# Will this change to a Trainium2 kernel pass its check?

The kernel runs 3 model parts in a row (eva02, sana, gemma270) on the 8 cores of one Trainium2 chip. It is written with Tile and Bass and kept as a source tree under src/, which a build step joins into one file. The check builds it, runs it in the instruction-level simulator with the race detector on, and compares the outputs with a reference. The source before the change passes.

## The change

~~~diff
--- a/src/common/arena.py
+++ b/src/common/arena.py
@@ -1,7 +1,7 @@
 from concourse import mybir
 F32, BF16 = mybir.dt.float32, mybir.dt.bfloat16
 SLOT, SLOTS = 7168, 14
-SIZES = {"consts": 5120, "rows": 5120, "cache": 34816, "land": 19200, "work": 48128, "ring": SLOTS * SLOT}
+SIZES = {"consts": 5696, "rows": 5120, "cache": 34816, "land": 19200, "work": 47552, "ring": SLOTS * SLOT}
 REGIONS, TOTAL = {}, 0
 for _name, _size in SIZES.items():
     REGIONS[_name] = (TOTAL, _size)
--- a/src/common/env.py
+++ b/src/common/env.py
@@ -10,13 +10,14 @@
         self.tc, self.arena, self.ins, self.nc = tc, arena, ins, tc.nc
         self.lanes, self.stream, self.consts = Lanes(tc), Stream(tc, arena), Consts(tc, arena)
         e, s, g = (lambda n: ins["eva02_" + n]), (lambda n: ins["sana_" + n]), (lambda n: ins["gemma270_" + n])
-        self.vec_a = Vectors(tc, arena, "vec_a", 1856, [("e_" + n, e(n)) for n in ("g_a", "b_a", "g_m", "b_m", "g_hid", "b_hid", "b_q", "b_k", "b_v")]
+        self.vec_n = Vectors(tc, arena, "vec_n", 3392, [("e_" + n, e(n)) for n in ("g_a", "b_a")])
+        self.vec_a = Vectors(tc, arena, "vec_a", 1856, [("e_" + n, e(n)) for n in ("g_m", "b_m", "g_hid", "b_hid", "b_q", "b_k", "b_v")]
                              + [("g_" + n, g(n)) for n in ("g_a", "g_a2", "g_m", "g_m2", "g_qn", "g_kn")] + [("g_" + n, g(n)[0, :]) for n in ("cos", "sin")])
         self.vec_b = Vectors(tc, arena, "vec_b", 2624, [("s_" + n, s(n)) for n in ("g_a", "b_a", "g_m", "b_m", "b_q", "b_mup")])
         self.rows = RowBias(tc, arena, "rows", "rows", 0, 2496, [
             ("e_b_down", 0, 0, e("b_down")), ("s_b_mdown", 0, 1344, s("b_mdown")), ("e_b_up", 32, 0, e("b_up")), ("s_b_v", 32, 1344, s("b_v")),
             ("e_b_o", 64, 0, e("b_o")), ("s_b_o", 64, 1344, s("b_o")), ("e_b_gate", 96, 0, e("b_gate")), ("s_b_k", 96, 1344, s("b_k"))])
-        self.sems, self.norms = {}, {n: scratch(arena, n, 3392 + 256 * i) for i, n in enumerate(NORMS)}
+        self.sems, self.norms = {}, {n: scratch(arena, n, 4160 + 256 * i) for i, n in enumerate(NORMS)}
     def sem(self, name):
         if name not in self.sems:
             self.sems[name] = self.tc.alloc_semaphore(name)
--- a/src/common/stream.py
+++ b/src/common/stream.py
@@ -8,9 +8,15 @@
         self.filled = [tc.alloc_semaphore(f"filled{i}") for i in range(SLOTS)]
         self.level = [0] * SLOTS
         self.slots = [arena.place(f"slot{i}", [128, SLOT // 2], BF16, "ring", i * SLOT) for i in range(SLOTS)]
+        self.fences = {}
         self.loads, self.issued, self.taken, self.credit, self.target = [], 0, 0, {}, {}
     def add(self, loads):
         self.loads += loads
+    def fence(self, name):
+        self.fences[name] = len(self.loads)
+    def lift(self, name, s, lane, count):
+        del self.fences[name]
+        self.pump(s, after=(lane, count))
     def slot(self, n):
         return self.slots[n % SLOTS]
     def view(self, n):
@@ -26,7 +32,7 @@
     def pump(self, s, upto=None, after=None):
         if after:
             self.nc.sync.wait_ge(after[0].sem, after[1])
-        while self.issued < min(upto or len(self.loads), len(self.loads)):
+        while self.issued < min([upto or len(self.loads), len(self.loads), *self.fences.values()]):
             n = self.issued
             if n >= SLOTS:
                 if n - SLOTS not in self.credit:
--- a/src/common/vectors.py
+++ b/src/common/vectors.py
@@ -11,8 +11,7 @@
         self.landed, self.total = tc.alloc_semaphore(name), 0
     def load(self, s, queue, clear):
         if clear:
-            n = s.dve.sig(self.nc.vector.memset(self.rows[:], 0.0))
-            queue.wait_ge(s.dve.sem, n)
+            queue.wait_ge(s.dve.sem, s.dve.sig(self.nc.vector.memset(self.rows[:], 0.0)))
         s.uses(self.rows)
         for key, vec in self.entries:
             at, full = self.col[key], vec.shape[0] // 128
@@ -24,7 +23,7 @@
                 self.total += 16
     def transpose(self, s, ident, ready, bank):
         s.pe.wait_dma(self.landed, self.total)
-        s.pe.wait(s.dve, ready)
+        s.pe.wait(s.dve, max(ready, s.dve.n))
         ps = self.arena.bank16(bank)[:, 0:self.n]
         n = s.pe.sig(self.nc.tensor.transpose(ps, self.rows[0:self.n, :], ident[0:self.n, 0:self.n]))
         s.dve.wait(s.pe, n)
--- a/src/eva02/attention.py
+++ b/src/eva02/attention.py
@@ -8,9 +8,10 @@
     warm = lambda bank, n: spin(env.nc, s, env.arena, bank, env.consts.ident, t["raw"][:, K, 0:512], n, [])
     for u in ((K, 0), (K, 1), (Q, 0)):
         pr.matmuls(u, range(4))
-    for u in ((K, 0), (K, 1), (Q, 0)):
-        pr.finish(u, range(4, 8))
+    pr.finish((K, 0), range(4, 8))
+    pr.finish((K, 1), range(4, 8))
     pr.turn((K, 0))
+    pr.finish((Q, 0), range(4, 8))
     pr.turn((K, 1))
     env.stream.pump(s, 14, after=(s.pe, pr.last))
     pr.matmuls((V, 0), range(4))
@@ -41,22 +42,17 @@
     mx.read[3] = [pr.read["val", 0]]
     s.pe.wait(*pr.turned[Q, 1])
     mx.prepare(0)
+    rows = mx.rows(0, 6)
     mix.open(0, mx.read[0] + mx.read[1])
     warm(7, 3)
-    rows = mx.rows(0, 6)
-    warm(7, 4)
     s.pe.wait(*pr.read["val", 1])
     def between(r):
         mx.unit(4 + r // 2, r % 2, 3)
-        if r < 2:
-            warm(4, 2)
     end = mix.chunk(0, 2, rows, between)
     mx.prepare(1)
-    s.pe.wait(*mix.s_read[0][0])
-    warm(0, 4)
+    rows = mx.rows(1, 6)
     mix.open(1, [])
-    rows = mx.rows(1, 6)
-    warm(7, 4)
+    warm(7, 3)
     mix.divide(0, 2, end, on_act=False)
     end = mix.chunk(1, 3, rows, between=lambda r: warm(7, 2) if r < 2 else None)
     for i in range(2):
--- a/src/eva02/hidden.py
+++ b/src/eva02/hidden.py
@@ -1,5 +1,6 @@
 from src.common.ops import ADD, FN, MULT, SUB
 from src.common.turn import Turner
+from src.common.warm import spin
 def scalars(env, s, t):
     nc, m = env.nc, (env.norms["e_h"], env.norms["e_p"])
     s.dve.sig(nc.vector.tensor_copy(t["stat_all"][:, 0], t["stat"][:]))
@@ -30,6 +31,7 @@
 def down_partner(env, s, t):
     nc, ar = env.nc, env.arena
     m, ready = scalars(env, s, t)
+    spin(nc, s, ar, 6, env.consts.ident, t["h2T"][:].rearrange("p a b -> p (a b)")[:, 0:512], 14, [])
     par = turned(env, s, t, 1, m[1], ready[1], [4, 5], [], (s.act, s.dve))
     par.pair(0)
     par.pair(1)
@@ -38,6 +40,8 @@
     for k in range(11):
         if k % 3 == 0:
             loads.append(env.stream.take(s))
+            if k == 0:
+                env.stream.lift("stats", s, s.pe, s.pe.n)
         if k % 2 == 0 and k // 2 + 2 < 6:
             par.pair(k // 2 + 2)
         elif k % 2:
@@ -52,7 +56,7 @@
     s.hold(s.act, s.act.sig(nc.scalar.copy(t["part_out"][:, 0:512], ar.bank(0))), t["part_out"], ar.pairs[0])
     s.dve.wait(s.pe, last[1])
     s.hold(s.dve, s.dve.sig(nc.vector.tensor_copy(t["part_out"][:, 512:1024], ar.bank(1))), t["part_out"], ar.pairs[0])
-    s.uses(t["hid"], t["hidT"], env.consts.half, env.vec_a.cols, *ar.pairs[2:])
+    s.uses(t["h2T"], t["hid"], t["hidT"], env.consts.half, env.vec_a.cols, *ar.pairs[2:])
     return loads
 def down_own(env, s, t, loads):
     last = {}
--- a/src/eva02/mlp_in.py
+++ b/src/eva02/mlp_in.py
@@ -28,9 +28,9 @@
     nc, ar, xh, v, pair = env.nc, env.arena, t["xh"], env.vec_a, env.arena.pairs[0]
     q = [norm.apply(xh[:, i * 256:i * 256 + 256], pair[:, i * 256:i * 256 + 256]) for i in range(4)]
     tiles = [(xh[:, k * 128:k * 128 + 128], q[k // 2], v("e_g_m", k), v("e_b_m", k), t["h2T"][:, k, :]) for k in range(8)]
-    got = Turner(nc, s, ar, env.consts.ident, tiles, [2, 3], lanes=(s.act, s.dve)).all()
-    for x in got[-1], got[-3]:
-        s.hold(*x, t["h2T"], ar.pairs[1])
+    got = Turner(nc, s, ar, env.consts.ident, tiles, [2, 3, 6, 7], lanes=(s.act, s.dve)).all()
+    for i, x in enumerate(got[1::2]):
+        s.hold(*x, t["h2T"], ar.pairs[(1, 1, 3, 3)[i]])
     s.act.wait(*q[3])
     a = s.act.sig(nc.scalar.copy(t["x2"][:], pair[:, :]))
     s.hold(s.act, a, pair, t["x2"])
--- a/src/eva02/own_norm.py
+++ b/src/eva02/own_norm.py
@@ -3,28 +3,30 @@
 from src.common.warm import spin
 def run(env, s, t, g):
     nc, c, x, xh = env.nc, env.consts, t["x_own"], t["xh"]
+    nc.scalar.preload_act_table_set("abs_reciprocal_sqrt_and_small")
     nc.sync.dma_start(out=x[:], in_=g("x")[:, :]).then_inc(env.sem("x_own"), 16)
+    env.vec_n.load(s, nc.scalar, False)
     c.load(nc.scalar)
-    env.vec_a.load(s, nc.scalar, True)
+    for i, n in enumerate(("cos", "sin")):
+        nc.scalar.dma_start(out=t["angles"][:, i], in_=g(n)[:, :].rearrange("(t p) c -> p t c", p=128)).then_inc(env.sem("angles"), 16)
     env.stream.pump(s, 1)
-    for i, n in enumerate(("cos", "sin")):
-        nc.sync.dma_start(out=t["angles"][:, i], in_=g(n)[:, :].rearrange("(t p) c -> p t c", p=128)).then_inc(env.sem("angles"), 16)
-    env.vec_b.load(s, nc.scalar, True)
-    env.rows.load(nc.scalar)
-    nc.scalar.preload_act_table_set("abs_reciprocal_sqrt_and_small")
+    env.vec_a.load(s, nc.sync, True)
+    env.vec_b.load(s, nc.sync, True)
+    env.rows.load(nc.sync)
     ready = c.make(s)
     norm = RowNorm(env, s, "e_a", 1e-6)
     s.dve.wait_dma(env.sem("x_own"), 16)
     norm.chunk(x[:, 0:512])
     norm.chunk(x[:, 512:1024])
     norm.finish()
-    v = env.vec_a
+    v = env.vec_n
     v.transpose(s, c.ident, ready, 7)
     s.act.wait(s.dve, v.ready)
     s.dve.wait(s.dve, v.ready)
+    before = [(s.dve, s.dve.n)]
     quarters = [norm.apply(xh[:, i * 256:i * 256 + 256], x[:, i * 256:i * 256 + 256]) for i in range(4)]
     tiles = [(xh[:, k * 128:k * 128 + 128], quarters[k // 2], v("e_g_a", k), v("e_b_a", k), (t["hT_a"], t["hT_b"])[k // 4][:, k % 4, :]) for k in range(8)]
-    got = Turner(nc, s, env.arena, c.ident, tiles, [0, 1, 2, 3], lanes=(s.act, s.dve)).all()
+    got = Turner(nc, s, env.arena, c.ident, tiles, [0, 1, 2, 3], before, lanes=(s.act, s.dve)).all()
     for k in (1, 3, 5, 7):
         s.hold(*got[k], (t["hT_a"], t["hT_b"])[k // 4])
     s.uses(x, xh, t["angles"], env.rows.tile, *(env.arena.pairs[i] for i in (0, 1, 3)))
@@ -35,7 +37,8 @@
     for i in range(2):
         for h in range(2):
             n = s.pool.sig(nc.gpsimd.tensor_copy(ex[:, i, :, h], t["angles"][:, i].unsqueeze(3).to_broadcast([128, 8, 32, 2])))
-    spin(nc, s, ar, 6, c.ident, c.half[:].rearrange("p a b -> p (a b)"), 8, [])
+    spin(nc, s, ar, 6, c.ident, c.half[:].rearrange("p a b -> p (a b)"), 10, [])
+    env.vec_a.transpose(s, c.ident, 0, 7)
     env.vec_b.transpose(s, c.ident, 0, 7)
     s.pe.wait(s.pool, n)
     for i in range(2):
@@ -45,6 +48,6 @@
         s.act.wait(s.pe, p)
         a = s.act.sig(nc.scalar.copy(t["trig"][:, i], ar.bank16(4 + i)))
     nc.scalar.preload_act_table_set("natural_log_exp_and_others")
-    spin(nc, s, ar, 6, c.ident, t["expand"][:, 0, 0:512], 24, [])
+    spin(nc, s, ar, 6, c.ident, t["expand"][:, 0, 0:512], 30, [])
     s.uses(t["expand"], t["angles"], t["trig"], c.half, ar.pairs[2], ar.pairs[3])
 
--- a/src/eva02/plan.py
+++ b/src/eva02/plan.py
@@ -9,7 +9,7 @@
     "probs": ([128, 6, 2, 512], BF16, "work", 23552),
     "recip": ([128, 512], F32, "work", 35840),
     "x_own": ([128, 1024], BF16, "work", 39936),
-    "xh": ([128, 1024], BF16, "work", 41984),
+    "xh": ([128, 1024], BF16, "work", 37888),
     "hT_a": ([128, 4, 128], BF16, "work", 44032),
     "hT_b": ([128, 4, 128], BF16, "work", 45056),
     "x2": ([128, 1024], F32, "work", 0),
--- a/src/gemma270/mlp.py
+++ b/src/gemma270/mlp.py
@@ -1,4 +1,4 @@
-from src.common.ops import ADD, FN, MULT, X
+from src.common.ops import ADD, FN, MULT
 from src.gemma270.project import bc
 from src.gemma270.rms import rstd, scale
 def norm(env, s, t):
@@ -45,11 +45,16 @@
     return s.dve.sig(nc.vector.tensor_copy(t["part"][:], ar.bank(5)[:, 0:80]))
 def final(env, s, t):
     nc, ar, v, y = env.nc, env.arena, env.vec_a, t["y_sum"]
-    n = s.dve.sig(nc.vector.tensor_reduce(out=y[:].rearrange("p k c -> p (k c)"), in_=t["parts"][:].rearrange("p r f -> p f r"), axis=X, op=ADD))
-    s.dve.wait(s.dve, n)
-    n = s.dve.sig(nc.vector.tensor_tensor(out=t["sq"][:], in0=y[:].rearrange("p k c -> p (k c)"), in1=y[:].rearrange("p k c -> p (k c)"), op=MULT))
+    for r in range(8):
+        x = nc.tensor.matmul(ar.bank(7)[:, 0:80], env.consts.ident, t["parts"][:, r, :], start=r == 0, stop=r == 7)
+    p = s.pe.sig(x)
+    s.dve.wait(s.pe, p)
+    s.act.wait(s.pe, p)
+    s.dve.sig(nc.vector.tensor_copy(y[:].rearrange("p k c -> p (k c)"), ar.bank(7)[:, 0:80]))
+    s.act.wait(s.dve, s.dve.n)
+    n = s.act.sig(nc.scalar.activation(out=t["sq"][:], in_=ar.bank(7)[:, 0:80], func=FN.Square))
     sq = t["sq"][:].rearrange("p (k c) -> p k c", k=5)
-    r = rstd(env, s, [sq[:, k] for k in range(5)], 6, t["r_m"][:], 640, (s.dve, n))
+    r = rstd(env, s, [sq[:, k] for k in range(5)], 6, t["r_m"][:], 640, (s.act, n))
     g = v.cols[:, v.col["g_g_m2"]:v.col["g_g_m2"] + 5].unsqueeze(2)
     tmp = t["h_n"][:].rearrange("p (k c) -> p k c", k=5)
     n = scale(env, s, y[:], y[:], bc(t["r_m"][:].unsqueeze(1), [128, 5, 16]), bc(g, [128, 5, 16]), tmp, r)
--- a/src/gemma270/plan.py
+++ b/src/gemma270/plan.py
@@ -8,12 +8,12 @@
     ("p_T", [128, 2, 18, 4], BF16), ("sums", [128, 8], F32), ("mix_g", [128, 4, 2, 2], BF16), ("r_o", [128, 2], F32),
     ("y_n", [128, 10], F32), ("x2_g", [128, 5, 2], F32), ("r_m", [128, 16], F32),
     ("h_n", [128, 80], F32), ("h2_g", [128, 5, 16], BF16), ("ge", [128, 2, 16], F32), ("hid_g", [128, 2, 16], BF16),
-    ("part", [128, 80], F32), ("y_sum", [128, 5, 16], F32), ("out_T", [128, 5, 16], BF16),
+    ("part", [128, 80], BF16), ("y_sum", [128, 5, 16], F32), ("out_T", [128, 5, 16], BF16),
     ("out_g", [128, 640], BF16),
 ]
 def plan():
     out = {"KT": ([128, 2, 2, 2176], BF16, "cache", 17408), "V": ([128, 2, 17, 256], BF16, "cache", 0),
-           "x_in": ([128, 8, 10], BF16, "land", 15712), "x2_all": ([128, 8, 10], F32, "land", 15872), "parts": ([128, 8, 80], F32, "land", 16192)}
+           "x_in": ([128, 8, 10], BF16, "land", 15712), "x2_all": ([128, 8, 10], F32, "land", 15872), "parts": ([128, 8, 80], BF16, "land", 16192)}
     at = 39808
     for name, shape, dt in SMALL:
         size = 4 if dt == F32 else 2
--- a/src/gemma270/project.py
+++ b/src/gemma270/project.py
@@ -16,16 +16,16 @@
     nc, ar, h = env.nc, env.arena, t["h"]
     (a, wa), (b, wb), (c, wkv) = (env.stream.take(s) for _ in range(3))
     s.pe.wait(s.dve, ready)
-    for k in range(5):
-        v = nc.tensor.matmul(ar.bank(2)[0:2, 0:256], h[:, k, :], wkv[:, 1, k, :], start=k == 0, stop=k == 4)
-    p_v = s.pe.sig(v)
     for m in range(10):
         for k in range(5):
             w = (wa[:, k] if k < 3 else wb[:, k - 3])[:, m * 128:m * 128 + 128] if m < 8 else wkv[:, 0, k, m % 2 * 128:m % 2 * 128 + 128]
             v = nc.tensor.matmul(ar.bank(1)[:, 2 * m:2 * m + 2], w, h[:, k, :], start=k == 0, stop=k == 4)
     p = s.pe.sig(v)
+    for k in range(5):
+        v = nc.tensor.matmul(ar.bank(2)[0:2, 0:256], h[:, k, :], wkv[:, 1, k, :], start=k == 0, stop=k == 4)
+    p_v = s.pe.sig(v)
     for n in (a, b, c):
-        env.stream.give(s, n, p)
+        env.stream.give(s, n, p_v)
     s.act.wait(s.pe, p)
     q = s.act.sig(nc.scalar.activation(out=t["sq_qk"][:], in_=ar.bank(1)[:, 0:20], func=FN.Square))
     s.act.wait(s.pe, p_v)
--- a/src/sana/attend.py
+++ b/src/sana/attend.py
@@ -31,7 +31,7 @@
         cols = slice(n * 384, n * 384 + 384)
         env.rows.open(c.ones, ar.bank(5 + n)[:, 0:384], "s_b_o", cols)
         nc.tensor.matmul(ar.bank(5 + n)[:, 0:384], c.ident, t["y"][:, cols], start=False, stop=False)
-    spin(nc, s, ar, 4, c.ident, t["hT_s"][:].rearrange("p a b -> p (a b)")[:, 0:512], 4, [])
+    spin(nc, s, ar, 4, c.ident, t["hT_s"][:].rearrange("p a b -> p (a b)")[:, 0:512], 6, [])
 def gather_states(env, s, t):
     nc, ar, bd = env.nc, env.arena, t["bd"]
     ps = ar.bank(3)[:, 0:297].rearrange("p (j f) -> p j f", f=33)
--- a/src/sana/enter.py
+++ b/src/sana/enter.py
@@ -16,9 +16,10 @@
     s.act.wait(s.dve, a)
     c = s.act.sig(nc.scalar.copy(x[:, 1024:1152], x[:, 0:128]))
     s.hold(s.act, c, x)
+    before = [(s.act, s.act.n), (s.dve, s.dve.n)]
     q = [norm.apply(xh[:, i * 256:i * 256 + 256], x[:, i * 256:i * 256 + 256]) for i in range(4)]
     tiles = [(xh[:, k % 8 * 128:k % 8 * 128 + 128], q[k % 8 // 2], v("s_g_a", k), v("s_b_a", k), t["hT_s"][:, k, :]) for k in range(9)]
-    return Turner(nc, s, ar, env.consts.ident, tiles, [6, 7, 3], [(s.act, s.act.n), (s.dve, s.dve.n)], lanes=(s.act, s.dve)).all()
+    return Turner(nc, s, ar, env.consts.ident, tiles, [6, 7, 3], before, lanes=(s.act, s.dve)).all()
 def keys_values(env, s, t, h):
     nc, ar, c = env.nc, env.arena, env.consts
     for w in h[0:1] + h[5:6]:
--- a/src/sana/layer.py
+++ b/src/sana/layer.py
@@ -2,16 +2,19 @@
 from src.eva02 import hidden
 from src.gemma270 import cache, hand
 from src.sana import attend, enter, mlp
+def attend_pe(s):
+    return s.pe.n
 def attention(env, s, t):
     q = attend.query(env, s, t)
     attend.open_residual(env, s, t)
-    cache.turn_keys(env, s, t, 2, [4])
+    cache.turn_keys(env, s, t, 2, [3, 4], lanes=(s.act, s.dve))
+    bd = attend.gather_states(env, s, t)
+    env.stream.lift("states", s, s.pe, attend_pe(s))
     hand.prepare(env, s, t)
-    bd = attend.gather_states(env, s, t)
     mx = attend.mix(env, s, t, q, bd)
     norm = mlp.out_projection(env, s, t, mx)
-    cache.turn_keys(env, s, t, 3, [0, 1, 2], [(s.dve, s.dve.n)])
-    h2, x3 = mlp.second_norm(env, s, t, norm)
+    free = cache.turn_keys(env, s, t, 3, [0, 1, 2])
+    h2, x3 = mlp.second_norm(env, s, t, norm, free)
     for x in h2[-1], h2[-2]:
         s.hold(*x, t["h2T_s"])
     s.hold(*x3, t["x3"])
@@ -41,6 +44,7 @@
             src = env.arena.bank((6, 7, 0)[n])[:, 0:384]
             v = lane.sig(nc.scalar.copy(t["part_s"][:, cols], src) if lane is s.act else nc.vector.tensor_copy(t["part_s"][:, cols], src))
             s.hold(lane, v, t["part_s"], env.arena.pairs[3], env.arena.pairs[0])
+        nc.scalar.preload_act_table_set("abs_reciprocal_sqrt_and_small")
         s.hold(*own[11], env.arena.pairs[1], env.arena.pairs[0])
         s.hold(*par[11], env.arena.pairs[1], env.arena.pairs[2], t["hidT_s"])
         s.uses(t["h2T_s"], t["h2T_s_par"], env.vec_b.cols)
--- a/src/sana/mlp.py
+++ b/src/sana/mlp.py
@@ -15,13 +15,13 @@
     for n, _ in loads:
         env.stream.give(s, n, p)
     norm.finish()
+    spin(nc, s, ar, 0, env.consts.ident, t["mixT"][:].rearrange("p a b -> p (a b)")[:, 0:512], 4, [])
     return norm
-def second_norm(env, s, t, norm):
+def second_norm(env, s, t, norm, free):
     nc, ar, xh, v = env.nc, env.arena, t["xh_s"], env.vec_b
-    spin(nc, s, ar, 3, env.consts.ident, t["mixT"][:].rearrange("p a b -> p (a b)")[:, 0:512], 6, [(s.act, s.act.n), (s.dve, s.dve.n - 4)])
     q = [norm.apply(xh[:, n * 384:n * 384 + 384], ar.bank(5 + n)[:, 0:384]) for n in range(3)]
     tiles = [(xh[:, k * 128:k * 128 + 128], q[k // 3], v("s_g_m", k), v("s_b_m", k), t["h2T_s"][:, k, :]) for k in range(9)]
-    got = Turner(nc, s, ar, env.consts.ident, tiles, [3, 4], lanes=(s.act, s.dve)).all()
+    got = Turner(nc, s, ar, env.consts.ident, tiles, [3, 4, 0, 1, 2], free, lanes=(s.act, s.dve)).all()
     s.act.wait(*q[2])
     for n in range(3):
         a = s.act.sig(nc.scalar.copy(t["x3"][:, n * 384:n * 384 + 384], ar.bank(5 + n)[:, 0:384]))
--- a/src/schedule.py
+++ b/src/schedule.py
@@ -16,10 +16,13 @@
     st.add(gemma_loads.keys(g, 0))
     st.add(eva[10:])
     st.add(gemma_loads.keys(g, 1))
-    st.add(sana[:9])
+    st.add(sana[:5])
+    st.fence("stats")
+    st.add(sana[5:9])
     st.add(gemma_loads.keys(g, 2))
     st.add(sana[9:12])
     st.add(gemma_loads.keys(g, 3))
+    st.fence("states")
     st.add(sana[12:])
     st.add(gemma_loads.weights(g))
 def run(env, outs):
@@ -34,7 +37,7 @@
         y0.store(ex)
         sana_layer.mlp_sections(env, t, ex)
         y1.send(ex)
+        y1.store(ex)
         gemma_layer.attention_section(env, t, ex)
-        y1.store(ex)
         gemma_layer.mlp_sections(env, t, ex, outs[2])
 
~~~

## Review

The change alters arena regions, Turner guards and gemma270 dtypes and adds fences to the load stream. What do the sections of src/sana/layer.py contain, and where do the gather of states and the key turns stand?

~~~text
$ cat -n src/sana/layer.py | sed -n '1,64p'
1	from src.common.ops import ADD
2	from src.eva02 import hidden
3	from src.gemma270 import cache, hand
4	from src.sana import attend, enter, mlp
5	def attention(env, s, t):
6	    q = attend.query(env, s, t)
7	    attend.open_residual(env, s, t)
8	    cache.turn_keys(env, s, t, 2, [4])
9	    hand.prepare(env, s, t)
10	    bd = attend.gather_states(env, s, t)
11	    mx = attend.mix(env, s, t, q, bd)
12	    norm = mlp.out_projection(env, s, t, mx)
13	    cache.turn_keys(env, s, t, 3, [0, 1, 2], [(s.dve, s.dve.n)])
14	    h2, x3 = mlp.second_norm(env, s, t, norm)
15	    for x in h2[-1], h2[-2]:
16	        s.hold(*x, t["h2T_s"])
17	    s.hold(*x3, t["x3"])
18	    s.uses(*(t[n] for n in ("xh_s", "hT_s", "every", "qT", "bd", "mix_s", "mixT", "rden", "y")))
19	    s.uses(env.consts.half, env.vec_b.cols, env.rows.tile, *env.arena.pairs)
20	def enter_section(env, t, ex, loads):
21	    with env.lanes.section("s_enter") as s:
22	        enter.run(env, s, t, hidden.down_own(env, s, t, loads))
23	    ex.gather("states", t["every"][:], t["state"][:])
24	    env.stream.settle()
25	def attention_section(env, t, ex):
26	    with env.lanes.section("s_attention") as s:
27	        attention(env, s, t)
28	    ex.to_partner("h2_s", t["h2T_s_par"][:], t["h2T_s"][:])
29	    env.stream.settle()
30	def mlp_sections(env, t, ex):
31	    section, nc = env.lanes.section, env.nc
32	    with section("s_up") as s:
33	        nc.scalar.preload_act_table_set("gelu_apprx_tanh_and_others")
34	        up, down = [], []
35	        own = mlp.up(env, s, t, 0, t["h2T_s"], up, (0, 1, 2), [], False)
36	        par = mlp.up(env, s, t, 1, t["h2T_s_par"], up, (3, 4, 5), [], True)
37	        done = mlp.down(env, s, t, 1, down, (6, 7, 0), par, False, [own[3]])
38	        for n in range(3):
39	            cols, lane = slice(n * 384, n * 384 + 384), (s.dve, s.act, s.dve)[n]
40	            lane.wait(s.pe, done[n])
41	            src = env.arena.bank((6, 7, 0)[n])[:, 0:384]
42	            v = lane.sig(nc.scalar.copy(t["part_s"][:, cols], src) if lane is s.act else nc.vector.tensor_copy(t["part_s"][:, cols], src))
43	            s.hold(lane, v, t["part_s"], env.arena.pairs[3], env.arena.pairs[0])
44	        s.hold(*own[11], env.arena.pairs[1], env.arena.pairs[0])
45	        s.hold(*par[11], env.arena.pairs[1], env.arena.pairs[2], t["hidT_s"])
46	        s.uses(t["h2T_s"], t["h2T_s_par"], env.vec_b.cols)
47	    ex.to_partner("part_s", t["part_s_in"][:], t["part_s"][:])
48	    env.stream.settle()
49	    with section("s_down") as s:
50	        done = mlp.down(env, s, t, 0, down, (1, 2, 3), None, True, [])
51	        for n, _ in down:
52	            env.stream.give(s, n, done[2])
53	        x = s.dve.sig(nc.vector.tensor_tensor(out=t["x3"][:], in0=t["x3"][:], in1=t["part_s_in"][:], op=ADD))
54	        y = []
55	        s.dve.wait(s.dve, x)
56	        for n in range(3):
57	            cols = slice(n * 384, n * 384 + 384)
58	            s.dve.wait(s.pe, done[n])
59	            y.append((s.dve, s.dve.sig(nc.vector.tensor_tensor(out=t["y1"][:, cols], in0=t["x3"][:, cols], in1=env.arena.bank(1 + n)[:, 0:384], op=ADD))))
60	        s.hold(*y[2], t["y1"])
61	        hand.turn_last_rows(env, s, t, y[0:2], 4, [])
62	        s.uses(t["x3"], t["part_s_in"], t["hidT_s"], env.rows.tile, env.consts.half, *env.arena.pairs[0:3])
63	    ex.swap("tokens", t["x_in"][:], t["hand"][:].rearrange("p s k b -> p s (k b)"))
64	    env.stream.settle()
~~~

Hazards to close: unordered banks 3 and 4 and 0 to 2 in sana attention, the dropped wait before mix.open(1), fences without targets, bank 7 in gemma270 final, y1.store earlier. What does attend.py use?

~~~text
$ cat -n src/sana/attend.py | sed -n '1,73p'
1	from src.common.ops import ADD, FN, MAX, MULT
2	from src.common.turn import Turner
3	from src.common.warm import spin
4	def query(env, s, t):
5	    nc, ar, v = env.nc, env.arena, env.vec_b
6	    loads = [env.stream.take(s) for _ in range(3)]
7	    got = []
8	    for m in range(9):
9	        ps = ar.bank(m // 4)[:, m % 4 * 128:m % 4 * 128 + 128]
10	        for k in range(9):
11	            w = nc.tensor.matmul(ps, loads[k // 3][1][:, k % 3, m * 128:m * 128 + 128], t["hT_s"][:, k, :], start=k == 0, stop=k == 8)
12	        if m % 4 < 3 and m < 8:
13	            continue
14	        p = s.pe.sig(w)
15	        lane = (s.act, s.dve)[m // 4 % 2]
16	        lane.wait(s.pe, p)
17	        for i in range(m // 4 * 4, m + 1):
18	            src = ar.bank(m // 4)[:, i % 4 * 128:i % 4 * 128 + 128]
19	            if lane is s.act:
20	                x = nc.scalar.activation(out=t["qT"][:, i, :], in_=src, func=FN.Relu, bias=v("s_b_q", i), scale=1.0)
21	            else:
22	                x = nc.vector.tensor_scalar(out=t["qT"][:, i, :], in0=src, scalar1=v("s_b_q", i), scalar2=0.0, op0=ADD, op1=MAX)
23	            got.append((lane, lane.sig(x)))
24	    for n, _ in loads:
25	        env.stream.give(s, n, p)
26	    return got
27	def open_residual(env, s, t):
28	    nc, ar, c = env.nc, env.arena, env.consts
29	    env.rows.wait(s)
30	    for n in range(3):
31	        cols = slice(n * 384, n * 384 + 384)
32	        env.rows.open(c.ones, ar.bank(5 + n)[:, 0:384], "s_b_o", cols)
33	        nc.tensor.matmul(ar.bank(5 + n)[:, 0:384], c.ident, t["y"][:, cols], start=False, stop=False)
34	    spin(nc, s, ar, 4, c.ident, t["hT_s"][:].rearrange("p a b -> p (a b)")[:, 0:512], 4, [])
35	def gather_states(env, s, t):
36	    nc, ar, bd = env.nc, env.arena, t["bd"]
37	    ps = ar.bank(3)[:, 0:297].rearrange("p (j f) -> p j f", f=33)
38	    for r in range(8):
39	        v = nc.tensor.matmul(ar.bank(3)[:, 0:297], env.consts.ident, t["every"][:, r, :], start=r == 0, stop=r == 7)
40	    p = s.pe.sig(v)
41	    got = []
42	    for q in range(4):
43	        lane = (s.dve, s.act)[q // 2]
44	        lane.wait(s.pe, p)
45	        r = slice(q * 32, q * 32 + 32)
46	        for dst, src in ((bd[r, :, q * 32:q * 32 + 32], ps[r, :, 0:32]), (bd[r, :, 128 + q:129 + q], ps[r, :, 32:33])):
47	            n = lane.sig(nc.vector.tensor_copy(dst, src) if lane is s.dve else nc.scalar.copy(dst, src))
48	        got.append((lane, n))
49	    return got
50	def mix(env, s, t, q, bd):
51	    nc, ar = env.nc, env.arena
52	    for w in bd:
53	        s.pe.wait(*w)
54	    ready = []
55	    for b in range(3):
56	        ps = ar.bank(b)[:, 0:396].rearrange("p (j f) -> p j f", f=132)
57	        for w in (q[3], q[7], q[8])[b:b + 1]:
58	            s.pe.wait(*w)
59	        for j in range(3):
60	            s.pe.wait(*q[3 * b + j])
61	            v = nc.tensor.matmul(ps[:, j], t["qT"][:, 3 * b + j, :], t["bd"][:, 3 * b + j, :], start=True, stop=True)
62	        p = s.pe.sig(v)
63	        s.dve.wait(s.pe, p)
64	        rd = t["rden"][:, b].rearrange("p (j h) -> p j h", h=4)
65	        n = s.dve.sig(nc.vector.tensor_scalar(out=rd, in0=ps[:, :, 128:132], scalar1=1e-6, scalar2=None, op0=ADD))
66	        s.dve.wait(s.dve, n)
67	        n = s.dve.sig(nc.vector.reciprocal(out=rd, in_=rd))
68	        s.dve.wait(s.dve, n)
69	        out = t["mix_s"][:, b * 384:b * 384 + 384].rearrange("p (j h e) -> p j h e", j=3, h=4)
70	        src = ps[:, :, 0:128].rearrange("p j (h e) -> p j h e", h=4)
71	        ready.append((s.dve, s.dve.sig(nc.vector.tensor_tensor(out=out, in0=src, in1=rd.unsqueeze(3).to_broadcast([128, 3, 4, 32]), op=MULT))))
72	    tiles = [(t["mix_s"][:, k * 128:k * 128 + 128], ready[k // 3], None, None, t["mixT"][:, k, :]) for k in range(9)]
73	    return Turner(nc, s, ar, env.consts.ident, tiles, [3, 4], bd, lanes=(s.act, s.dve)).all()
~~~

src/sana/layer.py calls cache.turn_keys with banks 3 and 4 ahead of gather_states after the change. How does src/gemma270/cache.py pass free and lanes, and does it return anything that second_norm can take as a free list?

~~~text
$ cat -n src/gemma270/cache.py | sed -n '1,27p'
1	from src.gemma270.loads import KEY_TILES
2	def load_values(env, s, t, lane, n):
3	    nc = env.nc
4	    nc.sync.wait_ge(lane.sem, n)
5	    for b in range(2):
6	        nc.sync.dma_start(out=t["V"][:, b], in_=env.ins["gemma270_v_past"][b, 0].rearrange("(p t) e -> p t e", p=128)).then_inc(env.sem("values"), 16)
7	    s.uses(t["V"])
8	def turn_keys(env, s, t, i, banks, free=(), lanes=None):
9	    nc, ar = env.nc, env.arena
10	    b, t0, t1 = KEY_TILES[i]
11	    load, w = env.stream.take(s)
12	    lanes, read, n = lanes or (s.act,), {}, 0
13	    for j in range(2):
14	        for a in range(t0, t1, 4):
15	            z, bank, lane = min(a + 4, t1), banks[n % len(banks)], lanes[n % len(lanes)]
16	            for x in read.get(bank, free):
17	                s.pe.wait(*x)
18	            for k in range(a, z):
19	                v = nc.tensor.transpose(ar.bank16(bank)[:, (k - a) * 128:(k - a) * 128 + 128], w[:, k - t0, j * 128:j * 128 + 128], env.consts.ident)
20	            p = s.pe.sig(v)
21	            lane.wait(s.pe, p)
22	            dst, src = t["KT"][:, b, j, a * 128:z * 128], ar.bank16(bank)[:, 0:(z - a) * 128]
23	            read[bank] = [(lane, lane.sig(nc.scalar.copy(dst, src) if lane is s.act else nc.vector.tensor_copy(dst, src)))]
24	            n += 1
25	    env.stream.give(s, load, p)
26	    s.uses(t["KT"])
27	    return [x for r in read.values() for x in r]
~~~

The change drops the free list of turn_keys 3 on banks 0, 1 and 2 and hands its return to second_norm. What do out_projection and second_norm in src/sana/mlp.py wait on and which banks do they use?

~~~text
$ cat -n src/sana/mlp.py | sed -n '1,68p'
1	from src.common.norm import RowNorm
2	from src.common.ops import ADD, FN
3	from src.common.turn import Turner
4	from src.common.warm import spin
5	def out_projection(env, s, t, mx):
6	    nc, ar = env.nc, env.arena
7	    norm = RowNorm(env, s, "s_m", 1e-5)
8	    loads = [env.stream.take(s) for _ in range(3)]
9	    for n in range(3):
10	        for k in range(9):
11	            s.pe.wait(*mx[k])
12	            v = nc.tensor.matmul(ar.bank(5 + n)[:, 0:384], t["mixT"][:, k, :], loads[k // 3][1][:, k % 3, n * 384:n * 384 + 384], start=False, stop=k == 8)
13	        p = s.pe.sig(v)
14	        norm.chunk(ar.bank(5 + n)[:, 0:384], (s.pe, p))
15	    for n, _ in loads:
16	        env.stream.give(s, n, p)
17	    norm.finish()
18	    return norm
19	def second_norm(env, s, t, norm):
20	    nc, ar, xh, v = env.nc, env.arena, t["xh_s"], env.vec_b
21	    spin(nc, s, ar, 3, env.consts.ident, t["mixT"][:].rearrange("p a b -> p (a b)")[:, 0:512], 6, [(s.act, s.act.n), (s.dve, s.dve.n - 4)])
22	    q = [norm.apply(xh[:, n * 384:n * 384 + 384], ar.bank(5 + n)[:, 0:384]) for n in range(3)]
23	    tiles = [(xh[:, k * 128:k * 128 + 128], q[k // 3], v("s_g_m", k), v("s_b_m", k), t["h2T_s"][:, k, :]) for k in range(9)]
24	    got = Turner(nc, s, ar, env.consts.ident, tiles, [3, 4], lanes=(s.act, s.dve)).all()
25	    s.act.wait(*q[2])
26	    for n in range(3):
27	        a = s.act.sig(nc.scalar.copy(t["x3"][:, n * 384:n * 384 + 384], ar.bank(5 + n)[:, 0:384]))
28	    return got, (s.act, a)
29	def up(env, s, t, tile, src, loads, banks, free, give):
30	    nc, ar, v, got, width = env.nc, env.arena, env.vec_b, [], lambda m: 128 if m < 11 else 32
31	    for w in free:
32	        s.pe.wait(*w)
33	    for k in range(9):
34	        if k % 2 == 0 and len(loads) < 5:
35	            loads.append(env.stream.take(s))
36	        w = loads[k // 2][1][:, k % 2]
37	        for m in list(range(8)) + ([11, 8, 9, 10] if k == 8 else [8, 9, 10, 11]):
38	            p = width(m)
39	            ps = ar.bank(banks[m // 4])[0:p, m % 4 * 128:m % 4 * 128 + 128]
40	            x = nc.tensor.matmul(ps, w[:, m * 128:m * 128 + p], src[:, k, :], start=k == 0 and m % 4 == 0, stop=k == 8 and m in (3, 7, 10))
41	        n = s.pe.sig(x)
42	        if give and (k % 2 or k == 8):
43	            env.stream.give(s, loads[k // 2][0], n)
44	    s.act.wait(s.pe, n)
45	    for m in range(12):
46	        p = width(m)
47	        ps = ar.bank(banks[m // 4])[0:p, m % 4 * 128:m % 4 * 128 + 128]
48	        a = s.act.sig(nc.scalar.activation(out=t["hidT_s"][0:p, tile, m, :], in_=ps, func=FN.Gelu_apprx_tanh, bias=v("s_b_mup", m)[0:p], scale=1.0))
49	        got.append((s.act, a))
50	    return got
51	def down(env, s, t, tile, loads, banks, hid, bias, free):
52	    nc, ar, done = env.nc, env.arena, {}
53	    for w in free:
54	        s.pe.wait(*w)
55	    for n in range(3):
56	        if bias:
57	            env.rows.open(env.consts.ones, ar.bank(banks[n])[:, 0:384], "s_b_mdown", slice(n * 384, n * 384 + 384))
58	    for k in range(12):
59	        if k % 3 == 0 and len(loads) < 4:
60	            loads.append(env.stream.take(s))
61	        if hid:
62	            s.pe.wait(*hid[k])
63	        p = 128 if k < 11 else 32
64	        for n in range(3):
65	            x = nc.tensor.matmul(ar.bank(banks[n])[:, 0:384], t["hidT_s"][0:p, tile, k, :], loads[k // 3][1][0:p, k % 3, n * 384:n * 384 + 384], start=not bias and k == 0, stop=k == 11)
66	            if k == 11:
67	                done[n] = s.pe.sig(x)
68	    return done
~~~

Which KEY_TILES does src/gemma270/loads.py give?

~~~text
$ grep -rnE 'KEY_TILES|Load\(|for .* in |return|by_rows' src/gemma270/loads.py
1:from src.common.stream import Load, by_rows
2:KEY_TILES = ((0, 0, 9), (0, 9, 17), (1, 0, 9), (1, 9, 17))
4:    b, t0, t1 = KEY_TILES[i]
5:    return [Load((t1 - t0, 256), [(lambda v: v, g("k_past")[b, 0].rearrange("(p t) e -> p t e", p=128)[:, t0:t1, :])])]
7:    out = [Load((n, 1024), by_rows(g("w_q"), k, k + n)) for k, n in ((0, 3), (3, 2))]
8:    out.append(Load((2, 5, 256), [x for i, n in enumerate(("w_k", "w_v")) for x in by_rows(g(n), 0, 5, lambda v, i=i: v[:, i], step=5)]))
9:    out += [Load((n, 640), by_rows(g("w_o"), k, k + n, step=2)) for k, n in ((0, 5), (5, 3))]
10:    out.append(Load((2, 5, 256), [x for i, n in enumerate(("w_gate", "w_up")) for x in by_rows(g(n), 0, 5, lambda v, i=i: v[:, i], step=5)]))
11:    out.append(Load((2, 640), by_rows(g("w_down"), 0, 2, step=2)))
12:    return out
~~~

KEY_TILES[2] is 9 tiles, so turn_keys makes six groups and group 4 is an ACT copy from bank 3. The race hazard on bank 3 depends on how the simulator judges two engines on one PSUM bank. Which pages in docs describe the race detector?

~~~text
$ grep -rnE '[Rr]ace detect|happens.before|data race|race_detect|vector clock' docs
(library or docs, not printed)
~~~

A docs page on PSUM says unordered accesses of two engines to one bank and quadrant are reported; src/sana/attend.py and src/gemma270/cache.py leave the bank 3 copy of turn_keys unordered. A second open hazard is the dropped PE wait before mix.open(1). What does src/eva02/attention.py order around mx.rows, mix.open, the warm spins and between?

~~~text
$ cat -n src/eva02/attention.py | sed -n '1,66p'
1	from src.common.warm import spin
2	from src.eva02.mixing import Mixing
3	from src.eva02.project import K, Q, V, Projections
4	from src.eva02.scores import Maxima
5	from src.gemma270 import cache
6	def run(env, s, t):
7	    pr, mx, mix = Projections(env, s, t), Maxima(env, s, t), Mixing(env, s, t)
8	    warm = lambda bank, n: spin(env.nc, s, env.arena, bank, env.consts.ident, t["raw"][:, K, 0:512], n, [])
9	    for u in ((K, 0), (K, 1), (Q, 0)):
10	        pr.matmuls(u, range(4))
11	    for u in ((K, 0), (K, 1), (Q, 0)):
12	        pr.finish(u, range(4, 8))
13	    pr.turn((K, 0))
14	    pr.turn((K, 1))
15	    env.stream.pump(s, 14, after=(s.pe, pr.last))
16	    pr.matmuls((V, 0), range(4))
17	    pr.turn((Q, 0))
18	    pr.finish((V, 0), range(4, 8))
19	    pr.matmuls((Q, 1), range(4))
20	    for u in ((K, 0), (K, 1), (Q, 0)):
21	        s.pe.wait(*pr.turned[u])
22	    mx.unit(0, 0, 0, [pr.read[K, 1]])
23	    mx.unit(0, 1, 1, [pr.read[V, 0], pr.read[Q, 0]])
24	    pr.finish((Q, 1), range(4, 8))
25	    mx.unit(1, 0, 0)
26	    pr.matmuls((V, 1), range(4))
27	    pr.turn((Q, 1), on_pool=True)
28	    mx.unit(1, 1, 1)
29	    pr.finish((V, 1), range(4, 8))
30	    env.stream.give(s, pr.load, pr.last)
31	    cache.load_values(env, s, t, s.pe, pr.last)
32	    mx.unit(2, 0, 0)
33	    pr.values(0, 6, pr.free[6])
34	    mx.unit(2, 1, 1)
35	    pr.values(1, 4, [pr.read[V, 1], pr.read[Q, 1]])
36	    s.pe.wait(*pr.free[7][0])
37	    mx.unit(3, 0, 0)
38	    warm(7, 3)
39	    mx.unit(3, 1, 1)
40	    warm(7, 4)
41	    mx.read[3] = [pr.read["val", 0]]
42	    s.pe.wait(*pr.turned[Q, 1])
43	    mx.prepare(0)
44	    mix.open(0, mx.read[0] + mx.read[1])
45	    warm(7, 3)
46	    rows = mx.rows(0, 6)
47	    warm(7, 4)
48	    s.pe.wait(*pr.read["val", 1])
49	    def between(r):
50	        mx.unit(4 + r // 2, r % 2, 3)
51	        if r < 2:
52	            warm(4, 2)
53	    end = mix.chunk(0, 2, rows, between)
54	    mx.prepare(1)
55	    s.pe.wait(*mix.s_read[0][0])
56	    warm(0, 4)
57	    mix.open(1, [])
58	    rows = mx.rows(1, 6)
59	    warm(7, 4)
60	    mix.divide(0, 2, end, on_act=False)
61	    end = mix.chunk(1, 3, rows, between=lambda r: warm(7, 2) if r < 2 else None)
62	    for i in range(2):
63	        s.hold(*mix.s_read[i][0], env.arena.pairs[i])
64	    mix.divide(1, 3, end, on_act=True)
65	    names = ("all_a", "all_b", "raw", "trig", "turn_a", "turn_b", "qk", "val", "probs", "m_row", "max_part", "max_neg", "max_t", "recip", "mix")
66	    s.uses(*(t[n] for n in names), env.consts.half, env.vec_a.cols)
~~~

src/eva02/attention.py is the caller of mixing with open, chunk, divide and s_read. In src/eva02/mixing.py, which waits guard the banks that open(1, []) writes?

~~~text
$ cat -n src/eva02/mixing.py | sed -n '1,73p'
1	from src.common.ops import FN, MULT
2	ROWS = [slice(0, 64), slice(64, 128)]
3	PROBS = 6
4	class Mixing:
5	    def __init__(self, env, s, t):
6	        self.s, self.t, self.nc, self.ar, self.c = s, t, env.nc, env.arena, env.consts
7	        self.n, self.s_read, self.p_read, self.rec_read = 0, [[], []], [None] * PROBS, []
8	    def open(self, ch, waits):
9	        for w in waits:
10	            self.s.pe.wait(*w)
11	        self.ahead = [self._dots(ch, r) for r in range(2)]
12	    def chunk(self, ch, out_pair, waits, between=None):
13	        for w in waits:
14	            self.s.pe.wait(*w)
15	        exps = []
16	        for r in range(9):
17	            if r < 8:
18	                exps.append(self._scores(ch, r))
19	                if between:
20	                    between(r)
21	            if r > 0:
22	                self._products(r - 1, out_pair, exps[r - 1])
23	        return self.s.pe.n
24	    def _dots(self, ch, r):
25	        k, c5 = self.n % 2, slice(ch * 512, ch * 512 + 512)
26	        self.n += 1
27	        for w in self.s_read[k]:
28	            self.s.pe.wait(*w)
29	        for h in range(2):
30	            qk = self.t["qk"]
31	            self.nc.tensor.matmul(self.ar.pairs[k][:, h * 512:h * 512 + 512], qk[ROWS[h], 1, r * 128:r * 128 + 128], qk[ROWS[h], 0, c5], start=True, stop=False)
32	        return k, (self.n - 1) % PROBS
33	    def _scores(self, ch, r):
34	        nc, s, t = self.nc, self.s, self.t
35	        k, slot = self.ahead[r] if r < 2 else self._dots(ch, r)
36	        c5 = slice(ch * 512, ch * 512 + 512)
37	        for h in range(2):
38	            one = slice(h * 64, h * 64 + 1)
39	            v = nc.tensor.matmul(self.ar.pairs[k][:, h * 512:h * 512 + 512], self.c.ones[one, :], t["m_row"][one, c5], start=False, stop=True)
40	        p = s.pe.sig(v)
41	        if self.p_read[slot]:
42	            s.act.wait(*self.p_read[slot])
43	        s.act.wait(s.pe, p)
44	        a = s.act.sig(nc.scalar.activation(out=t["probs"][:, slot].rearrange("p h c -> p (h c)"), in_=self.ar.pairs[k][:, :], func=FN.Exp, scale=0.125))
45	        self.s_read[k] = [(s.act, a)]
46	        return slot, a
47	    def _products(self, r, out_pair, exp):
48	        nc, s, t = self.nc, self.s, self.t
49	        slot, a = exp
50	        s.pe.wait(s.act, a)
51	        for b in range(2):
52	            for h in range(2):
53	                lhs = self.c.ones[:, 0:64] if b else t["val"][:, r, h * 64:h * 64 + 64]
54	                v = nc.tensor.matmul(self.ar.pairs[out_pair][ROWS[h], b * 512:b * 512 + 512], lhs, t["probs"][:, slot, h, :], start=r == 0, stop=r == 7)
55	        self.p_read[slot] = (s.pe, s.pe.sig(v))
56	    def divide(self, ch, out_pair, ready, on_act):
57	        nc, s, t, rec = self.nc, self.s, self.t, self.t["recip"]
58	        o = self.ar.pairs[out_pair]
59	        if on_act:
60	            for w in self.rec_read:
61	                s.act.wait(*w)
62	            s.act.wait(s.pe, ready)
63	            a = s.act.sig(nc.scalar.activation(out=rec[:], in_=o[:, 512:1024], func=FN.Ln))
64	            s.act.wait(s.act, a)
65	            a = s.act.sig(nc.scalar.activation(out=rec[:], in_=rec[:], func=FN.Exp, scale=-1.0))
66	            s.dve.wait(s.act, a)
67	        else:
68	            s.dve.wait(s.pe, ready)
69	            a = s.dve.sig(nc.vector.reciprocal(out=rec[:], in_=o[:, 512:1024]))
70	            s.dve.wait(s.dve, a)
71	        n = s.dve.sig(nc.vector.tensor_tensor(out=t["mix"][:, ch * 4:ch * 4 + 4, :].rearrange("p a b -> p (a b)"), in0=o[:, 0:512], in1=rec[:], op=MULT))
72	        self.rec_read = [(s.dve, n)]
73	        s.hold(s.dve, n, o)
~~~

In mixing.py line 27 covers open(1). In src/eva02/scores.py, which banks and waits do rows, prepare and unit have?

~~~text
$ cat -n src/eva02/scores.py | sed -n '1,41p'
1	from src.common.ops import MAX, MULT, X
2	ROWS = [slice(0, 64), slice(64, 128)]
3	class Maxima:
4	    def __init__(self, env, s, t):
5	        self.s, self.t, self.nc, self.ar, self.c = s, t, env.nc, env.arena, env.consts
6	        self.read = {}
7	    def unit(self, i, half, pair, free=()):
8	        nc, s, qk, banks = self.nc, self.s, self.t["qk"], self.ar.pairs[pair]
9	        for w in list(free) + self.read.get(pair, []):
10	            s.pe.wait(*w)
11	        for h in range(2):
12	            r = ROWS[h]
13	            v = nc.tensor.matmul(banks[:, h * 512:h * 512 + 512], qk[r, 0, i * 128:i * 128 + 128], qk[r, 1, half * 512:half * 512 + 512], start=True, stop=True)
14	        p = s.pe.sig(v)
15	        s.dve.wait(s.pe, p)
16	        n = s.dve.sig(nc.vector.tensor_reduce(out=self.t["max_part"][:, i, half], in_=banks[:].rearrange("p (h c) -> p h c", h=2), axis=X, op=MAX))
17	        self.read[pair] = [(s.dve, n)]
18	    def prepare(self, ch):
19	        nc, s, t = self.nc, self.s, self.t
20	        i4 = slice(ch * 4, ch * 4 + 4)
21	        s.dve.wait(s.dve, s.dve.n)
22	        n = s.dve.sig(nc.vector.tensor_tensor(out=t["max_t"][:], in0=t["max_part"][:, i4, 0], in1=t["max_part"][:, i4, 1], op=MAX))
23	        s.dve.wait(s.dve, n)
24	        self.ready = s.dve.sig(nc.vector.tensor_scalar(out=t["max_neg"][:, :, i4].rearrange("p h i -> p i h"), in0=t["max_t"][:], scalar1=-1.0, scalar2=None, op0=MULT))
25	    def rows(self, ch, bank):
26	        nc, s, t = self.nc, self.s, self.t
27	        for w in self.read[bank // 2]:
28	            s.pe.wait(*w)
29	        s.pe.wait(s.dve, self.ready)
30	        ps = self.ar.bank(bank)
31	        for h in range(2):
32	            for j in range(4):
33	                v = nc.tensor.matmul(ps[h * 64:h * 64 + 1, j * 128:j * 128 + 128], t["max_neg"][:, h, ch * 4 + j:ch * 4 + j + 1], self.c.ident, start=True, stop=True)
34	        p = s.pe.sig(v)
35	        c5 = slice(ch * 512, ch * 512 + 512)
36	        s.dve.wait(s.pe, p)
37	        s.act.wait(s.pe, p)
38	        n = s.dve.sig(nc.vector.tensor_copy(t["m_row"][0:1, c5], ps[0:1, :]))
39	        a = s.act.sig(nc.scalar.copy(t["m_row"][64:65, c5], ps[64:65, :]))
40	        self.read[bank // 2] = [(s.dve, n), (s.act, a)]
41	        return self.read[bank // 2]
~~~

The V matmuls of gemma270 move behind the Q and K matmuls, so p no longer covers bank 2. Which engines in src/gemma270/project.py read bank 2 and bank 1, and on which count does each wait?

~~~text
$ cat -n src/gemma270/project.py | sed -n '1,49p'
1	from src.common.ops import ADD, FN, MULT
2	from src.gemma270.rms import rstd, scale
3	def bc(ap, shape):
4	    return ap.to_broadcast(shape)
5	def tokens(t):
6	    return t["x_in"][:, 7].rearrange("p (k b) -> p k b", b=2)
7	def first_norm(env, s, t):
8	    nc, x, v = env.nc, tokens(t), env.vec_a
9	    sq = t["sq"][:, 0:10].rearrange("p (k b) -> p k b", b=2)
10	    n = s.dve.sig(nc.vector.tensor_tensor(out=sq, in0=x, in1=x, op=MULT))
11	    r = rstd(env, s, [sq[:, k] for k in range(5)], 0, t["r_x"][:], 640, (s.dve, n))
12	    g = v.cols[:, v.col["g_g_a"]:v.col["g_g_a"] + 5].unsqueeze(2)
13	    tmp = t["tmp"][:].rearrange("p (k b) -> p k b", b=2)
14	    return scale(env, s, t["h"][:], x, bc(t["r_x"][:].unsqueeze(1), [128, 5, 2]), bc(g, [128, 5, 2]), tmp, r)
15	def products(env, s, t, ready):
16	    nc, ar, h = env.nc, env.arena, t["h"]
17	    (a, wa), (b, wb), (c, wkv) = (env.stream.take(s) for _ in range(3))
18	    s.pe.wait(s.dve, ready)
19	    for k in range(5):
20	        v = nc.tensor.matmul(ar.bank(2)[0:2, 0:256], h[:, k, :], wkv[:, 1, k, :], start=k == 0, stop=k == 4)
21	    p_v = s.pe.sig(v)
22	    for m in range(10):
23	        for k in range(5):
24	            w = (wa[:, k] if k < 3 else wb[:, k - 3])[:, m * 128:m * 128 + 128] if m < 8 else wkv[:, 0, k, m % 2 * 128:m % 2 * 128 + 128]
25	            v = nc.tensor.matmul(ar.bank(1)[:, 2 * m:2 * m + 2], w, h[:, k, :], start=k == 0, stop=k == 4)
26	    p = s.pe.sig(v)
27	    for n in (a, b, c):
28	        env.stream.give(s, n, p)
29	    s.act.wait(s.pe, p)
30	    q = s.act.sig(nc.scalar.activation(out=t["sq_qk"][:], in_=ar.bank(1)[:, 0:20], func=FN.Square))
31	    s.act.wait(s.pe, p_v)
32	    s.act.sig(nc.scalar.copy(t["v_new"][0:2, :], ar.bank(2)[0:2, 0:256]))
33	    return q
34	def turned(env, s, t, squares):
35	    nc, c, n_ = env.nc, t["turn_c"], t["qk_n"]
36	    sq = t["sq_qk"][:].rearrange("p (h j b) -> p h j b", h=5, j=2)
37	    r = rstd(env, s, [sq[:, :, j] for j in range(2)], 3, t["r_qk"][:], 256, (s.act, squares))
38	    nc.scalar.preload_act_table_set("exp_and_others")
39	    s.dve.wait(*r)
40	    rb = bc(t["r_qk"][:].rearrange("p (h b) -> p h b", h=5).unsqueeze(2), [128, 5, 2, 2])
41	    ps = env.arena.bank(1)[:, 0:20].rearrange("p (h j b) -> p h j b", h=5, j=2)
42	    n = s.dve.sig(nc.vector.tensor_tensor(out=n_[:], in0=ps, in1=rb, op=MULT))
43	    s.dve.wait(s.dve, n)
44	    s.dve.sig(nc.vector.tensor_tensor(out=t["qk_u"][:], in0=n_[:], in1=bc(c[:, 0].unsqueeze(3), [128, 5, 2, 2]), op=MULT))
45	    for j in range(2):
46	        n = s.dve.sig(nc.vector.tensor_tensor(out=t["qk_w"][:, :, j], in0=n_[:, :, 1 - j], in1=bc(c[:, 1, :, j:j + 1], [128, 5, 2]), op=MULT))
47	    s.dve.wait(s.dve, n)
48	    s.dve.sig(nc.vector.tensor_tensor(out=t["q_T"][:], in0=t["qk_u"][:, 0:4], in1=t["qk_w"][:, 0:4], op=ADD))
49	    return s.dve.sig(nc.vector.tensor_tensor(out=t["k_new"][:, :, 0:2], in0=t["qk_u"][:, 4], in1=t["qk_w"][:, 4], op=ADD))
~~~

In src/gemma270/project.py ACT waits on p_v before it copies bank 2, so that reorder is covered. The bank 3 copy before gather_states stays unordered. Does the check report that conflict on the changed kernel?

## Verdict

1. The change lets turn_keys 2 use banks 3 and 4 with ACT and DVE, then calls gather_states. Before, it used bank 4 alone, so bank 3 was fresh.
2. KEY_TILES[2] is (1, 0, 9): three groups for each of two j, six in all. Groups 0, 2 and 4 take bank 3 and ACT, groups 1, 3 and 5 take bank 4 and DVE (cache.py 13-24). Line 16 makes PE wait for the previous copy of a bank only when it refills it; group 5 waits for group 3. Nothing makes PE wait for the ACT copy of group 4 before gather_states starts.
3. gather_states (attend.py 38-39) starts its matmuls in bank 3 with no PE wait for the ACT copy of group 4, and the returned list of turn_keys is dropped. ACT reads and PE writes one bank unordered: this weighs most and should fire.
4. Closed: turn_keys 3 on banks 0 to 2 and the spin on bank 0 follow mx waits (mlp.py 11, attend.py 72); open(1, []) has mixing.py 27; rows waits in scores.py 27-29; V copy waits p_v (project.py 31).
5. Open, weighed lower: y1.store's queue, both fences' load counts, bank 7 before final.

Forecast: data race.

## The check

~~~text
tile_stack_eva02_sana_gemma270.py: 42 modules, 1644 lines
E   concourse.bass_interp.WorkerRaceCondition: Worker process crashed during simulation: 1 (exit code 1), 2 (exit code 1), 3 (exit code 1), 4 (exit code 1), 5 (exit code 1), 7 (exit code 1)
E   Worker 1 raised bass_rust.PsumBankConflict: PSUM bank conflict (core 0): PE WRITE(pair1) and the earlier Activation READ(pair1) both use PSUM bank 3, partitions 0-31, and nothing orders them: the earlier instruction is Activation instruction #92 and engine PE is only synchronized with Activation instructions through #91. Two engines may not access one 2048-byte PSUM bank within the same 32-partition quadrant at the same time, reads included and whether or not their bytes overlap (here partitions 0-127 on Activation and 0-127 on PE): the bank is one single-ported RAM per partition and the hardware does not arbitrate. On trn2 the NEFF runs to completion and NRT reports TRAINIUM_NC_ERROR_TYPE_PSUM_COLLISION (NRT_EXEC_COMPLETED_WITH_ERR, code 1004), a colliding read can return corrupted data and a colliding Activation or DVE write is mostly dropped; measured for every pairing of a PE write, an Activation read or write and a DVE read or write in one block, clean across quadrants and across banks. Order the two with a semaphore wait, or put them on different banks. (neuron-cc's schedul
E   Prior Instruction I-3788 : ACT TensorCopy wait:S[pe1]>=44 out=[dt.bfloat16@timed_kernel/KT_188_set+7040:[[8704, 128], [1, 512]]] in=[dt.bfloat16@pair1_set+1024:[[2048, 128], [1, 512]]]  update:S[act1]++1 layer=timed_kernel
E   Current Instruction I-3793 :  PE Matmult wait:S[DMAHOSTGEN3_88]>=32 out=[dt.float32@pair1_set+512:[[1024, 128], [1, 297]]] in=[dt.bfloat16@timed_kernel/every_175_set:[[2376, 128], [1, 297]], dt.bfloat16@timed_kernel/tables_b_109_set:[[384, 128], [1, 128]]] start_tensor_calc=True stop_tensor_calc=False tile_size=(128, 128) tile_position=(0, 0)  layer=timed_kernel
E   Prior READ AP: PhysicalAccessPattern(ap=[[2048, 128], [1, 512]], offset=1024, dtype=dt.bfloat16, dynamic_ap_info=None, memref='pair1', memsetref='pair1_set', shape_register=None, bass_ap=None)
E   Current WRITE AP: PhysicalAccessPattern(ap=[[1024, 128], [1, 297]], offset=512, dtype=dt.float32, dynamic_ap_info=None, memref='pair1', memsetref='pair1_set', shape_register=None, bass_ap=None)
E   Prior Instruction Traceback:
E     File "test_sim_stack_eva02_sana_gemma270.py", line 1161, in test_tile_stack_eva02_sana_gemma270
E       _rtest()
E     File "test_sim_stack_eva02_sana_gemma270.py", line 867, in test_tile_stack_eva02_sana_gemma270
E       _ret = tile_stack_eva02_sana_gemma270_kernel(tc, ins, outs)
E     File "src/main.py:17, in tile_stack_eva02_sana_gemma270_kernel
E       schedule__run(common_env__Env(tc, common_arena__Arena(tc.nc, ctx), ins), outs)
E     File "src/schedule.py:36, in schedule__run
E       sana_layer__attention_section(env, t, ex)
E     File "src/sana/layer.py:30, in sana_layer__attention_section
E       sana_layer__attention(env, s, t)
E     File "src/sana/layer.py:10, in sana_layer__attention
E       gemma270_cache__turn_keys(env, s, t, 2, [3, 4], lanes=(s.act, s.dve))
E     File "src/gemma270/cache.py:23, in gemma270_cache__turn_keys
E       read[bank] = [(lane, lane.sig(nc.scalar.copy(dst, src) if lane is s.act else nc.vector.tensor_copy(dst, src)))]
E   Current Instruction Traceback:
E     File "test_sim_stack_eva02_sana_gemma270.py", line 1161, in test_tile_stack_eva02_sana_gemma270
E       _rtest()
E     File "test_sim_stack_eva02_sana_gemma270.py", line 867, in test_tile_stack_eva02_sana_gemma270
E       _ret = tile_stack_eva02_sana_gemma270_kernel(tc, ins, outs)
E     File "src/main.py:17, in tile_stack_eva02_sana_gemma270_kernel
E       schedule__run(common_env__Env(tc, common_arena__Arena(tc.nc, ctx), ins), outs)
E     File "src/schedule.py:36, in schedule__run
E       sana_layer__attention_section(env, t, ex)
E     File "src/sana/layer.py:30, in sana_layer__attention_section
E       sana_layer__attention(env, s, t)
E     File "src/sana/layer.py:11, in sana_layer__attention
E       bd = sana_attend__gather_states(env, s, t)
E     File "src/sana/attend.py:39, in sana_attend__gather_states
E       v = nc.tensor.matmul(ar.bank(3)[:, 0:297], env.consts.ident, t["every"][:, r, :], start=r == 0, stop=r == 7)
E   (The other workers' errors are in this exception's `raised`, and on stderr.)
1 failed
~~~

## Finding the cause

The check reported PsumBankConflict on bank 3 between the ACT copy of cache.py line 23 and the PE matmul of attend.py line 39, as the lines had shown. Does check.log name another conflict?

~~~text
$ grep -rnE 'raised bass_rust|PsumBankConflict: |RaceCondition:|Semaphore.*waiting' check.log
365:E   concourse.bass_interp.WorkerRaceCondition: Worker process crashed during simulation: 1 (exit code 1), 2 (exit code 1), 3 (exit code 1), 4 (exit code 1), 5 (exit code 1), 7 (exit code 1)
366:E   Worker 1 raised bass_rust.PsumBankConflict: PSUM bank conflict (core 0): PE WRITE(pair1) and the earlier Activation READ(pair1) both use PSUM bank 3, partitions 0-31, and nothing orders them: the earlier instruction is Activation instruction #92 and engine PE is only synchronized with Activation instructions th
~~~

The message names lines 10 and 11 of src/sana/layer.py. How do these lines stand in the changed file?

~~~text
$ cat -n src/sana/layer.py | sed -n '1,26p'
1	from src.common.ops import ADD
2	from src.eva02 import hidden
3	from src.gemma270 import cache, hand
4	from src.sana import attend, enter, mlp
5	def attend_pe(s):
6	    return s.pe.n
7	def attention(env, s, t):
8	    q = attend.query(env, s, t)
9	    attend.open_residual(env, s, t)
10	    cache.turn_keys(env, s, t, 2, [3, 4], lanes=(s.act, s.dve))
11	    bd = attend.gather_states(env, s, t)
12	    env.stream.lift("states", s, s.pe, attend_pe(s))
13	    hand.prepare(env, s, t)
14	    mx = attend.mix(env, s, t, q, bd)
15	    norm = mlp.out_projection(env, s, t, mx)
16	    free = cache.turn_keys(env, s, t, 3, [0, 1, 2])
17	    h2, x3 = mlp.second_norm(env, s, t, norm, free)
18	    for x in h2[-1], h2[-2]:
19	        s.hold(*x, t["h2T_s"])
20	    s.hold(*x3, t["x3"])
21	    s.uses(*(t[n] for n in ("xh_s", "hT_s", "every", "qT", "bd", "mix_s", "mixT", "rden", "y")))
22	    s.uses(env.consts.half, env.vec_b.cols, env.rows.tile, *env.arena.pairs)
23	def enter_section(env, t, ex, loads):
24	    with env.lanes.section("s_enter") as s:
25	        enter.run(env, s, t, hidden.down_own(env, s, t, loads))
26	    ex.gather("states", t["every"][:], t["state"][:])
~~~

The one conflict that this grep of check.log printed, that of worker 1, names bank 3 and ACT instruction 92. Which banks and tiles does hand.prepare in src/gemma270/hand.py touch, now that it runs after gather_states, and with which waits?

~~~text
$ cat -n src/gemma270/hand.py | sed -n '1,28p'
1	from src.common.ops import ADD, MULT
2	def turn_last_rows(env, s, t, ready, bank, free):
3	    nc, ar = env.nc, env.arena
4	    for w in ready + free:
5	        s.pe.wait(*w)
6	    for k in range(5):
7	        v = nc.tensor.transpose(ar.bank16(bank)[:, k * 128:k * 128 + 128], t["y1"][:, k * 128:k * 128 + 128], env.consts.ident)
8	    s.dve.wait(s.pe, s.pe.sig(v))
9	    src = ar.bank16(bank)[:, 0:640].rearrange("p (k t) -> p k t", k=5)[:, :, 112:128].rearrange("p k (s b) -> p s k b", b=2)
10	    s.hold(s.dve, s.dve.sig(nc.vector.tensor_copy(t["hand"][:], src)), t["hand"])
11	def prepare(env, s, t):
12	    nc, v, c = env.nc, env.vec_a, env.consts
13	    one = v.cols[:, v.col["g_g_a"]:v.col["g_g_a"] + 20]
14	    n = s.dve.sig(nc.vector.tensor_scalar(out=one, in0=one, scalar1=1.0, scalar2=None, op0=ADD))
15	    mul = lambda out, a, b, k=1.0: s.dve.sig(nc.vector.tensor_scalar(out=out, in0=a, scalar1=b, scalar2=k, op0=MULT, op1=MULT))
16	    for key, heads in (("g_g_qn", slice(0, 4)), ("g_g_kn", slice(4, 5))):
17	        n_h = heads.stop - heads.start
18	        at = v.col[key]
19	        lo_hi = v.cols[:, at:at + 2].unsqueeze(1).to_broadcast([128, n_h, 2])
20	        mul(t["turn_c"][:, 0, heads, :], lo_hi, v("g_cos"))
21	        mul(t["turn_c"][:, 1, heads, 0:1], v.cols[:, at + 1:at + 2].unsqueeze(1).to_broadcast([128, n_h, 1]), v("g_sin"), -1.0)
22	        mul(t["turn_c"][:, 1, heads, 1:2], v.cols[:, at:at + 1].unsqueeze(1).to_broadcast([128, n_h, 1]), v("g_sin"))
23	    for b in range(2):
24	        col = c.ident[:, b:b + 1].to_broadcast([128, 4])
25	        s.dve.sig(nc.vector.tensor_scalar(out=t["mask"][:, 4 * b:4 * b + 4], in0=col, scalar1=30000.0, scalar2=-30000.0, op0=MULT, op1=ADD))
26	    n = s.dve.sig(nc.vector.memset(t["k_new"][:], 0.0))
27	    s.uses(v.cols, t["turn_c"], t["mask"], t["k_new"])
28	    return n
~~~

Lines 11 to 28 of src/gemma270/hand.py put DVE work alone on vec_a columns, turn_c, mask and k_new and touch no PSUM bank. The fix hands the first entry returned by turn_keys, the last read of bank 3, to gather_states. Does the kernel pass with that wait?

The message names an ACT copy (instruction 92) that reads PSUM bank 3 and a PE matmul that writes it, with PE synchronized through ACT 91. The copy is src/gemma270/cache.py line 23, the matmul src/sana/attend.py line 39. The change gave turn_keys 2 the banks [3, 4] and the lanes (act, dve) at src/sana/layer.py line 10. KEY_TILES[2] spans 9 tiles, so 2*3=6 groups run: groups 0, 2 and 4 use bank 3 and ACT. PE waits for a copy when it refills the same bank, and no group follows group 4 on bank 3. Line 10 drops the list that turn_keys returns, and line 11 then starts gather_states in bank 3 with no wait for that copy. Before the change turn_keys 2 used bank 4 alone.

~~~diff
--- a/src/sana/attend.py
+++ b/src/sana/attend.py
@@ -32,9 +32,10 @@
         env.rows.open(c.ones, ar.bank(5 + n)[:, 0:384], "s_b_o", cols)
         nc.tensor.matmul(ar.bank(5 + n)[:, 0:384], c.ident, t["y"][:, cols], start=False, stop=False)
     spin(nc, s, ar, 4, c.ident, t["hT_s"][:].rearrange("p a b -> p (a b)")[:, 0:512], 6, [])
-def gather_states(env, s, t):
+def gather_states(env, s, t, free):
     nc, ar, bd = env.nc, env.arena, t["bd"]
     ps = ar.bank(3)[:, 0:297].rearrange("p (j f) -> p j f", f=33)
+    s.pe.wait(*free)
     for r in range(8):
         v = nc.tensor.matmul(ar.bank(3)[:, 0:297], env.consts.ident, t["every"][:, r, :], start=r == 0, stop=r == 7)
     p = s.pe.sig(v)
--- a/src/sana/layer.py
+++ b/src/sana/layer.py
@@ -7,8 +7,8 @@
 def attention(env, s, t):
     q = attend.query(env, s, t)
     attend.open_residual(env, s, t)
-    cache.turn_keys(env, s, t, 2, [3, 4], lanes=(s.act, s.dve))
-    bd = attend.gather_states(env, s, t)
+    read = cache.turn_keys(env, s, t, 2, [3, 4], lanes=(s.act, s.dve))
+    bd = attend.gather_states(env, s, t, read[0])
     env.stream.lift("states", s, s.pe, attend_pe(s))
     hand.prepare(env, s, t)
     mx = attend.mix(env, s, t, q, bd)
~~~

The conflict on bank 3 should go away, since PE waits for the ACT copy of group 4 before gather_states writes. The kernel likely passes; the remaining risk is a later fault in the sections after s_attention.

~~~text
tile_stack_eva02_sana_gemma270.py: 42 modules, 1645 lines
Relative error of output 0 in the simulator: 4.787e-03
Relative error of output 1 in the simulator: 4.311e-03
Relative error of output 2 in the simulator: 5.671e-03
1 passed
~~~

The fix was run again with one part left out at a time (lines of the changed kernel):
- src/sana/attend.py:35: needed; without it: E   TypeError: sana_attend__gather_states() takes 3 positional arguments but 4 were given
- src/sana/attend.py:38: needed; without it: E   concourse.bass_interp.WorkerRaceCondition: Worker process crashed during simulation: 3 (exit code 1), 4 (exit code 1), 7 (exit code 1)
- src/sana/layer.py:10: needed; without it: E   TypeError: sana_attend__gather_states() missing 1 required positional argument: 'free'

## Why

In s_attention the change gives turn_keys 2 the banks 3 and 4, with ACT and DVE as readers, and then calls gather_states, whose PE matmul (src/sana/attend.py) writes bank 3. Inside turn_keys (src/gemma270/cache.py) PE waits for a copy when it refills that copy's bank; the last ACT copy from bank 3 has no refill after it. The check raised PsumBankConflict on that copy and that matmul. With a PE wait on read[0] added in gather_states the kernel passed, and with that wait alone left out it failed again with WorkerRaceCondition.

Between turn_keys 2 and gather_states, the check passed where turn_keys 2 left bank 3 alone or where PE waited for the last copy from bank 3, and failed where turn_keys 2 used bank 3 and that wait was missing.

Read before the verdict: src/sana/layer.py:1-64, src/sana/attend.py:1-73, src/gemma270/cache.py:1-27, src/sana/mlp.py:1-68, src/eva02/attention.py:1-66, src/eva02/mixing.py:1-73, src/eva02/scores.py:1-41, src/gemma270/project.py:1-49.
